# Will this change to a Trainium2 kernel pass its check?

The kernel runs 3 model parts in a row (tinyllama, hgrn, minicpm2) on the 8 cores of one Trainium2 chip. It is written with Tile and Bass and kept as a source tree under src/, which a build step joins into one file. The check builds it, runs it in the instruction-level simulator with the race detector on, and compares the outputs with a reference. The source before the change passes.

## The change

~~~diff
--- a/src/common/types.py
+++ b/src/common/types.py
@@ -1,7 +1,7 @@
 from concourse import mybir
 BF16, F32 = mybir.dt.bfloat16, mybir.dt.float32
 ALU, ACT, AX = mybir.AluOpType, mybir.ActivationFunctionType, mybir.AxisListType
-PE, SP = mybir.EngineType.PE, mybir.EngineType.SP
+PE, POOL = mybir.EngineType.PE, mybir.EngineType.Pool
 P = 128
 CORES = 8
 ALL = ("core_a", "core_b", "hbm")
--- a/src/hgrn/enter.py
+++ b/src/hgrn/enter.py
@@ -1,21 +1,21 @@
 from src.common import norms
 from src.common.exchange import ROWS
 from src.common.types import ACT
-def prepare(kit, c):
+def send(kit, c):
     nc = kit.nc
     y = kit.kept["t_y"][c]
     gy, sq = kit.take(f"h_gy{c}"), kit.take(f"h_sq0{c}")
-    nc.scalar.activation(sq[:], y[:], ACT.Square)
     for j in range(2):
         nc.vector.tensor_scalar_mul(gy[:, j, :], y[:, j, :], kit.vectors.col("h_g_a", j))
-    kit.kept["h_ready"] = (gy, sq)
-def send(kit, c):
-    (gy, sq), ss = kit.kept.pop("h_ready"), kit.take(f"h_ss0{c}")
+    nc.scalar.activation(sq[:], y[:], ACT.Square)
+    gy_all = kit.boxes.next(c)
+    kit.line.gather(gy_all, gy[:])
+    kit.kept["h_ready"] = (gy_all, sq)
+    return kit.line.last
+def send_sums(kit, c):
+    (gy_all, sq), ss = kit.kept.pop("h_ready"), kit.take(f"h_ss0{c}")
     norms.square_sums(kit, [sq[:, j, :] for j in range(2)], ss[:])
-    gy_all, ss_all = kit.boxes.next(c), kit.boxes.next_row(c)
-    kit.line.gather(gy_all, gy[:])
-    landed = kit.line.last
+    ss_all = kit.boxes.next_row(c)
     kit.line.gather(ss_all, ss[:], ROWS)
     kit.kept.setdefault("h_in", []).append((gy_all, ss_all))
-    return landed
 
--- a/src/schedule.py
+++ b/src/schedule.py
@@ -7,7 +7,7 @@
 from src.common.kit import Kit
 from src.common.outputs import Outputs
 from src.common.stream import Stream
-from src.common.types import PE
+from src.common.types import PE, POOL
 from src.hgrn import enter as h_enter
 from src.hgrn import ffn as h_ffn
 from src.hgrn import oproj as h_oproj
@@ -35,7 +35,7 @@
         arena = Arena(sbuf, plan)
         mail = boxes.Boxes(arena)
         kit = Kit(tc, tc.nc, ins, outs, arena, Banks(psum), Stream(tc), mail, Line(tc, mail.all()))
-        with tc.manual_schedule(engines={PE}):
+        with tc.manual_schedule(engines={PE, POOL}):
             first_loads(kit)
             first_layer(kit)
             second_layer(kit)
@@ -84,17 +84,19 @@
     tail = ahead.steps()
     steps.run(tail[:1])
     steps.run(t_ffn.down(kit, 0))
-    h_enter.prepare(kit, 0)
+    landed = h_enter.send(kit, 0)
     steps.run(tail[1:2])
-    ahead.release(h_enter.send(kit, 0))
-    steps.run(tail[2:])
+    h_enter.send_sums(kit, 0)
+    steps.run(tail[2:4])
+    ahead.release(landed)
+    steps.run(tail[4:])
     push(h_ffn.down_loads(kit) + m_cache.key_loads(kit) + m_qkv.loads(kit))
     steps.run(h_project.steps(kit, 0))
     h_oproj.send(kit, 0)
     steps.run(t_ffn.down(kit, 1))
-    h_enter.prepare(kit, 1)
+    h_enter.send(kit, 1)
     h_oproj.run(kit, 0)
-    h_enter.send(kit, 1)
+    h_enter.send_sums(kit, 1)
     m_cache.turn_keys(kit, Evac(kit.nc), range(0, 4))
     steps.run(h_project.steps(kit, 1))
     h_oproj.send(kit, 1)
~~~

## Review

The change splits the entry of the second layer into send and send_sums and adds the Pool engine to the manual schedule. The first question is what src/schedule.py lists as the order of steps around the changed lines.

~~~text
$ cat -n src/schedule.py | sed -n '25,104p'
25	from src.tinyllama import attention as t_attention
26	from src.tinyllama import embed as t_embed
27	from src.tinyllama import ffn as t_ffn
28	from src.tinyllama import oproj as t_oproj
29	from src.tinyllama import plan as t_plan
30	from src.tinyllama import qkv as t_qkv
31	from src.tinyllama import vectors as t_vectors
32	def run(tc, ins, outs):
33	    plan = [*consts.PLAN, *workspace.PLAN, *boxes.PLAN, *outputs.PLAN, *t_plan.PLAN, *h_plan.PLAN, *m_plan.PLAN]
34	    with tc.sbuf_pool(name="arena", bufs=1) as sbuf, tc.psum_pool(name="banks", bufs=1) as psum:
35	        arena = Arena(sbuf, plan)
36	        mail = boxes.Boxes(arena)
37	        kit = Kit(tc, tc.nc, ins, outs, arena, Banks(psum), Stream(tc), mail, Line(tc, mail.all()))
38	        with tc.manual_schedule(engines={PE}):
39	            first_loads(kit)
40	            first_layer(kit)
41	            second_layer(kit)
42	            third_layer(kit)
43	def first_loads(kit):
44	    push = kit.stream.push
45	    push(t_embed.loads(kit))
46	    kit.start()
47	    t_embed.small_loads(kit)
48	    push(t_qkv.loads(kit))
49	    kit.find_core()
50	    push(t_oproj.loads(kit))
51	def first_layer(kit):
52	    push = kit.stream.push
53	    t_embed.run(kit)
54	    t_qkv.double_key(kit)
55	    t_qkv.run(kit)
56	    late = t_ffn.loads(kit)
57	    push(late[:6])
58	    t_vectors.add(kit)
59	    h_vectors.add(kit)
60	    m_setup.vectors(kit)
61	    t_attention.start(kit)
62	    t_attention.scores(kit, 0)
63	    t_attention.scores(kit, 1)
64	    t_attention.mix(kit, 0)
65	    t_attention.scores(kit, 2)
66	    t_attention.mix(kit, 1)
67	    t_oproj.send(kit, 0)
68	    t_attention.mix(kit, 2)
69	    t_oproj.send(kit, 1)
70	    kit.vectors.finish()
71	    h_project.biases(kit)
72	    m_setup.matrices(kit)
73	    for c in range(COUNT):
74	        mark = t_oproj.run(kit, c)
75	    push(late[6:] + t_ffn.down_loads(kit), after=mark)
76	    wave = t_ffn.gate_up(kit, 0).wave_steps(4)
77	    steps.run(wave[:1])
78	    push(h_project.loads(kit) + h_oproj.loads(kit) + h_ffn.loads(kit))
79	    steps.run(wave[1:])
80	def second_layer(kit):
81	    push = kit.stream.push
82	    ahead = t_ffn.gate_up(kit, 1)
83	    ahead.block()
84	    tail = ahead.steps()
85	    steps.run(tail[:1])
86	    steps.run(t_ffn.down(kit, 0))
87	    h_enter.prepare(kit, 0)
88	    steps.run(tail[1:2])
89	    ahead.release(h_enter.send(kit, 0))
90	    steps.run(tail[2:])
91	    push(h_ffn.down_loads(kit) + m_cache.key_loads(kit) + m_qkv.loads(kit))
92	    steps.run(h_project.steps(kit, 0))
93	    h_oproj.send(kit, 0)
94	    steps.run(t_ffn.down(kit, 1))
95	    h_enter.prepare(kit, 1)
96	    h_oproj.run(kit, 0)
97	    h_enter.send(kit, 1)
98	    m_cache.turn_keys(kit, Evac(kit.nc), range(0, 4))
99	    steps.run(h_project.steps(kit, 1))
100	    h_oproj.send(kit, 1)
101	    push(m_cache.value_loads(kit))
102	    m_setup.blanks(kit)
103	    m_qkv.double(kit)
104	    steps.run(h_ffn.gate_up(kit, 0).steps())
~~~

The lines show prepare and send at 87 to 97, ahead.block at 83 and ahead.release at 89. The next question is how src/common/arena.py places tiles in bytes, and what born and dies mean there.

~~~text
$ cat -n src/common/arena.py | sed -n '1,75p'
1	from dataclasses import dataclass
2	from concourse import mybir
3	from src.common.chunks import COUNT
4	from src.common.epochs import INDEX
5	ALIGN = 64
6	LIMIT = 207 * 1024
7	SMALL = 1024
8	@dataclass(frozen=True)
9	class Buf:
10	    name: str
11	    shape: tuple
12	    dtype: object
13	    born: str
14	    dies: str
15	    @property
16	    def bytes(self):
17	        n = mybir.dt.size(self.dtype)
18	        for extent in self.shape[1:]:
19	            n *= extent
20	        return -(-n // ALIGN) * ALIGN
21	    def meets(self, other):
22	        return INDEX[self.born] <= INDEX[other.dies] and INDEX[other.born] <= INDEX[self.dies]
23	def each(name, shape, dtype, born, dies):
24	    return [Buf(f"{name}{c}", shape, dtype, born, dies) for c in range(COUNT)]
25	def fit(order):
26	    at, top, placed = {}, 0, []
27	    for b in order:
28	        spot = 0
29	        for lo, hi in sorted((at[p.name], at[p.name] + p.bytes) for p in placed if p.meets(b)):
30	            if spot + b.bytes <= lo:
31	                break
32	            spot = max(spot, hi)
33	        at[b.name] = spot
34	        top = max(top, spot + b.bytes)
35	        placed.append(b)
36	    return at, top
37	def pack(bufs, rounds=600):
38	    order = sorted(bufs, key=lambda b: (b.bytes < SMALL, INDEX[b.born] - INDEX[b.dies], -b.bytes))
39	    large = sum(b.bytes >= SMALL for b in bufs)
40	    at, top = fit(order)
41	    seed = 1
42	    for _ in range(rounds):
43	        if top <= LIMIT:
44	            break
45	        seed = (seed * 1103515245 + 12345) % 2**31
46	        i, j = seed // 7 % large, seed // 7919 % large
47	        trial = list(order)
48	        trial.insert(j, trial.pop(i))
49	        found = fit(trial)
50	        if found[1] <= top:
51	            order, (at, top) = trial, found
52	    assert top <= LIMIT, f"the plan needs {top} bytes a partition"
53	    return at
54	class Arena:
55	    def __init__(self, pool, bufs):
56	        self.pool, self.bufs, self.at = pool, {b.name: b for b in bufs}, pack(bufs)
57	        assert len(self.bufs) == len(bufs), "two buffers of one name"
58	    def take(self, name):
59	        b = self.bufs.pop(name)
60	        return self.pool.tile(list(b.shape), b.dtype, name=name, offset=self.at[name])
61	    def again(self, name):
62	        b = self.bufs[name]
63	        return self.pool.tile(list(b.shape), b.dtype, name=name, offset=self.at[name])
64	    def take_chunks(self, name, count):
65	        return [self.take(f"{name}{i}") for i in range(count)]
~~~

arena.py packs by born and dies. The hazards to look at are a box reused too early and engine order. The next question is which lines of src define or call block, release, steps and wave_steps, and where the class behind ahead lies.

~~~text
$ grep -rnE 'def (block|release|steps|wave_steps|down|gate_up|_\w+)|\.(block|release)\(|^class ' src
src/minicpm2/ffn.py:42:def down(kit, w_down, hid):
src/schedule.py:83:    ahead.block()
src/schedule.py:89:    ahead.release(h_enter.send(kit, 0))
src/common/kit.py:7:class Kit:
src/common/outputs.py:5:class Outputs:
src/common/outputs.py:6:    def __init__(self, kit):
src/common/arena.py:9:class Buf:
src/common/arena.py:54:class Arena:
src/common/arena.py:55:    def __init__(self, pool, bufs):
src/common/banks.py:4:class Banks:
src/common/banks.py:5:    def __init__(self, pool):
src/common/stream.py:6:class Load:
src/common/stream.py:9:class Stream:
src/common/stream.py:10:    def __init__(self, tc):
src/common/evac.py:1:class Evac:
src/common/evac.py:2:    def __init__(self, nc, pattern="va"):
src/common/evac.py:4:    def _next(self):
src/common/consts.py:15:class Consts:
src/common/consts.py:16:    def __init__(self, kit):
src/common/consts.py:34:class Vectors:
src/common/consts.py:35:    def __init__(self, kit):
src/common/weights.py:10:class Weights:
src/common/weights.py:11:    def __init__(self, kit, name, k, parts, tiles=None):
src/common/boxes.py:10:class Boxes:
src/common/boxes.py:11:    def __init__(self, arena):
src/common/exchange.py:7:class Line:
src/common/exchange.py:8:    def __init__(self, tc, boxes):
src/common/workspace.py:9:class Ring:
src/common/workspace.py:10:    def __init__(self, arena, *names):
src/common/glu.py:4:class GateUp:
src/common/glu.py:5:    def __init__(self, kit, feed, weights, tiles, factors, hid, box):
src/common/glu.py:8:    def steps(self):
src/common/glu.py:10:    def wave_steps(self, parts):
src/common/glu.py:46:    def block(self):
src/common/glu.py:48:    def release(self, after):
src/common/glu.py:55:class Down:
src/common/glu.py:56:    def __init__(self, kit, box, w_down, tiles, x1, out):
src/common/glu.py:58:    def steps(self):
src/common/norms.py:21:class Factors:
src/common/norms.py:22:    def __init__(self, kit, sums, col, out, width):
(49 lines in all)
~~~

The order of epochs decides arena.py lines 21 to 22. The next question is what src/hgrn/plan.py gives as born and dies of the tiles h_gy, h_sq0, h_ss0.

~~~text
$ cat -n src/hgrn/plan.py | sed -n '1,70p'
1	from src.common import weights
2	from src.common.arena import Buf, each
3	from src.common.chunks import HALF, HALVES, WIDTH
4	from src.common.types import BF16, CORES, F32, P
5	from src.hgrn.config import CH, CT, D, HID, HID_TILES, KT, OWN
6	SCRATCH = ("pre", "side", "keep", "lose", "feed")
7	PLAN = [
8	    *weights.bufs("h_w_yuf", KT, 3 * CH, 1, "t_attend", "h_mix"),
9	    Buf("h_w_o", (CT, 2 * CORES, OWN), BF16, "t_attend", "h_mix"),
10	    *weights.bufs("h_w_gate", KT, HID, 1, "t_attend", "h_ffn"),
11	    *weights.bufs("h_w_up", KT, HID, 1, "t_attend", "h_ffn"),
12	    *weights.bufs("h_w_down", CORES * len(HID_TILES), OWN, 1, "h_project", "h_close"),
13	    Buf("h_half_bias", (CT, 2), F32, "start", "h_mix"),
14	    *each("h_gy", (P, 2, WIDTH), BF16, "t_ffn1", "h_mix"),
15	    *each("h_sq0", (P, 2, WIDTH), BF16, "t_ffn1", "h_mix"),
16	    *each("h_ss0", (1, WIDTH), F32, "t_ffn1", "h_mix"),
17	    *each("h_rstd0_col", (HALF, HALVES), F32, "h_project", "h_mix"),
18	    *each("h_rstd0", (P, WIDTH), F32, "h_project", "h_mix"),
19	    *[Buf(f"h_{name}{m}", (CT, 3 if name == "pre" else 1, WIDTH), F32, "h_project", "h_mix") for m in range(2) for name in SCRATCH],
20	    *[b for m in range(2) for b in each(f"h_trail{m}_", (CT, 1, WIDTH), F32, "h_project", "h_mix")],
21	    *each("h_mixT", (CT, 2, WIDTH), BF16, "h_project", "h_mix"),
22	    *each("h_x1", (P, 2, WIDTH), F32, "h_mix", "h_close"),
23	    *each("h_sq", (P, 2, WIDTH), BF16, "h_mix", "h_ffn"),
24	    *each("h_gx", (P, 2, WIDTH), BF16, "h_mix", "h_ffn"),
25	    *each("h_ss", (1, WIDTH), F32, "h_mix", "h_ffn"),
26	    *each("h_rstd_col", (HALF, HALVES), F32, "h_ffn", "h_ffn"),
27	    *each("h_rstd", (P, WIDTH), F32, "h_ffn", "h_ffn"),
28	    *each("h_hid", (P, len(HID_TILES), WIDTH), BF16, "h_ffn", "h_close"),
29	    *each("h_y", (P, 2, WIDTH), BF16, "h_ffn", "m_close"),
30	]
~~~

The next question is what src/common/epochs.py gives as the order of the epochs.

~~~text
$ cat -n src/common/epochs.py | sed -n '1,60p'
1	ORDER = (
2	    "start",
3	    "t_qkv",
4	    "t_attend",
5	    "t_mix",
6	    "t_ffn",
7	    "t_ffn1",
8	    "h_project",
9	    "h_mix",
10	    "h_ffn",
11	    "h_close",
12	    "m_qkv",
13	    "m_attend",
14	    "m_mix",
15	    "m_ffn",
16	    "m_close",
17	    "end",
18	)
19	INDEX = {name: i for i, name in enumerate(ORDER)}
~~~

The plan keeps h_gy, h_sq0 and h_ss0 from t_ffn1 to h_mix. glu.py lines 46 and 48 define block and release. The next question is what they hold.

~~~text
$ cat -n src/common/glu.py | sed -n '1,80p'
1	from src.common import norms
2	from src.common.matmul import accumulate
3	from src.common.types import ACT, P
4	class GateUp:
5	    def __init__(self, kit, feed, weights, tiles, factors, hid, box):
6	        self.kit, self.feed, self.weights, self.tiles, self.factors, self.hid = kit, feed, weights, tiles, factors, hid
7	        self.box, self.after, self.held, self.blocked = box, None, [], False
8	    def steps(self):
9	        return [lambda i=i: self.tile(i) for i in range(len(self.tiles))]
10	    def wave_steps(self, parts):
11	        return [*[lambda n=n: self.wave(n, parts) for n in range(parts)], self.settle]
12	    def wave(self, n, parts):
13	        nc, t = self.kit.nc, self.hid.shape[-1]
14	        if n == 0:
15	            self.banks = [self.kit.bank("acc", [P, 2, t]) for _ in self.tiles]
16	            self.factors.sums()
17	        lo, hi = len(self.feed) * n // parts, len(self.feed) * (n + 1) // parts
18	        for ps, (first, m) in zip(self.banks, self.tiles):
19	            for at, (k, rows, x) in enumerate(self.feed[lo:hi], lo):
20	                for half, w in enumerate(self.weights):
21	                    nc.tensor.matmul(ps[0:m, half, :], w.at(k, first, m, rows), x, start=at == half == 0, stop=at == len(self.feed) - 1, skip_group_check=True)
22	        if n == 0:
23	            self.factors.spread()
24	    def settle(self):
25	        for i, ps in enumerate(self.banks):
26	            self.leave(i, ps)
27	    def tile(self, i):
28	        nc, (lo, m), t = self.kit.nc, self.tiles[i], self.hid.shape[-1]
29	        if i == 0:
30	            self.factors.sums()
31	        ps = self.kit.bank("acc", [P, 2, t])
32	        for half, w in enumerate(self.weights):
33	            accumulate(nc, ps[0:m, half, :], [(w.at(k, lo, m, rows), x) for k, rows, x in self.feed])
34	        if i == 0:
35	            self.factors.spread()
36	        self.leave(i, ps)
37	    def leave(self, i, ps):
38	        nc, m, t = self.kit.nc, self.tiles[i][1], self.hid.shape[-1]
39	        both, act = self.kit.glu_work(i)
40	        nc.vector.tensor_mul(both[0:m], ps[0:m], self.factors.out[0:m].unsqueeze(1).to_broadcast([m, 2, t]))
41	        nc.scalar.activation(act[0:m], both[0:m, 0, :], ACT.Silu)
42	        nc.vector.tensor_mul(self.hid[0:m, i, :], act[0:m], both[0:m, 1, :])
43	        if i % 2:
44	            self.held.append(i - 1)
45	            self.send()
46	    def block(self):
47	        self.blocked = True
48	    def release(self, after):
49	        self.after, self.blocked = after, False
50	        self.send()
51	    def send(self):
52	        while self.held and not self.blocked:
53	            i = self.held.pop(0)
54	            self.kit.line.gather(self.box[:, :, i : i + 2, :], self.hid[:, i : i + 2, :], after=self.after)
55	class Down:
56	    def __init__(self, kit, box, w_down, tiles, x1, out):
57	        self.kit, self.box, self.w, self.tiles, self.x1, self.out = kit, box, w_down, tiles, x1, out
58	    def steps(self):
59	        pairs = range(0, len(self.tiles), 2)
60	        return [*[lambda i=i: self.pair(i) for i in pairs], self.leave]
61	    def pair(self, first):
62	        nc, t, last = self.kit.nc, self.out.shape[-1], len(self.tiles)
63	        if first == 0:
64	            self.ps = self.kit.bank("acc", [P, 2, t])
65	        for r in range(self.box.shape[1]):
66	            for i in range(first, min(first + 2, last)):
67	                m = self.tiles[i][1]
68	                for j in range(2):
69	                    begin, end = first == r == i == j == 0, r == self.box.shape[1] - 1 and i == last - 1
70	                    lhsT = self.w.at(r * last + i, j * P, P, m)
71	                    nc.tensor.matmul(self.ps[:, j, :], lhsT, self.box[0:m, r, i, :], start=begin, stop=end, skip_group_check=True)
72	    def leave(self):
73	        self.kit.nc.vector.tensor_add(self.out, self.ps[:], self.x1)
~~~

The next question is how src/common/norms.py forms the sums of squares.

~~~text
$ cat -n src/common/norms.py | sed -n '1,60p'
1	from src.common.types import ACT, ALU, P
2	EPS = 1e-6
3	def token_factors(kit, x, junks, out, width):
4	    nc = kit.nc
5	    for j, tile in enumerate(x):
6	        if j % 2 == 0:
7	            nc.scalar.activation(junks[0], tile[:], ACT.Square, accum_out=out[:, j : j + 1])
8	        else:
9	            nc.vector.scalar_tensor_tensor(junks[1], tile[:], 1.0, tile[:], ALU.mult, ALU.mult, accum_out=out[:, j : j + 1])
10	    finish(kit, out, out, 1.0 / width)
11	def finish(kit, out, sums, scale):
12	    nc = kit.nc
13	    nc.vector.tensor_scalar(out, sums, scale, EPS, ALU.mult, ALU.add)
14	    nc.gpsimd.tensor_tensor(out, out, kit.consts.minus_half[0 : out.shape[0]].to_broadcast(list(out.shape)), ALU.pow)
15	def square_sums(kit, squares, row):
16	    nc = kit.nc
17	    ps = kit.bank("tr", [1, row.shape[-1]])
18	    for i, sq in enumerate(squares):
19	        nc.tensor.matmul(ps[:], kit.consts.ones_col[0 : sq.shape[0], :], sq, start=i == 0, stop=i == len(squares) - 1)
20	    nc.vector.tensor_copy(row, ps[:])
21	class Factors:
22	    def __init__(self, kit, sums, col, out, width):
23	        self.kit, self.part_sums, self.col, self.out, self.width = kit, sums, col, out, width
24	    def sums(self):
25	        kit, (n, parts) = self.kit, self.col.shape
26	        ps = kit.bank("tr", [n, parts])
27	        for i in range(parts):
28	            lhsT = self.part_sums[:, i * n : (i + 1) * n]
29	            kit.nc.tensor.matmul(ps[:, i : i + 1], lhsT, kit.consts.ones_rows[0 : lhsT.shape[0], 0:1], start=True, stop=True)
30	        finish(kit, self.col, ps[:], 1.0 / self.width)
31	    def spread(self):
32	        spread(self.kit, self.col, self.out)
33	def spread(kit, col, out):
34	    nc = kit.nc
35	    n, parts = col.shape
36	    ps = kit.bank("tr", [P, parts * n])
37	    for i in range(parts):
38	        nc.tensor.matmul(ps[:, i * n : (i + 1) * n], col[:, i : i + 1].to_broadcast([n, P]), kit.consts.ident_f32[0:n, 0:n], start=True, stop=True)
39	    nc.scalar.copy(out, ps[:])
~~~

The steps of the first feed forward layer feed the list tail. The next question is what src/tinyllama/ffn.py builds in gate_up and down, and which boxes it takes.

~~~text
$ cat -n src/tinyllama/ffn.py | sed -n '1,70p'
1	from src.common import glu, norms
2	from src.common.stream import Load
3	from src.common.types import CORES, P
4	from src.common.weights import Weights, rows, zipped
5	from src.tinyllama.config import D, GU_PARTS, HID_TILES, KT
6	def loads(kit):
7	    kit.kept["t_w_gu"] = pair = [Weights(kit, f"t_w_{name}", KT, GU_PARTS) for name in ("gate", "up")]
8	    return zipped(*[w.loads((0, rows(kit.ins[f"tinyllama_w_{name}"]))) for w, name in zip(pair, ("gate", "up"))])
9	def down_loads(kit):
10	    kit.kept["t_w_down"] = w = Weights(kit, "t_w_down", CORES * len(HID_TILES), 2)
11	    src = kit.ins["tinyllama_w_down"].rearrange("(r n) f -> n r f", r=CORES)
12	    out = []
13	    for part, tile in enumerate(w.tiles):
14	        by_core = tile[:].rearrange("p (r i) f -> p r i f", i=len(HID_TILES))
15	        cores = slice(part * CORES // 2, (part + 1) * CORES // 2)
16	        out.append(Load(tile, tuple((by_core[0:m, :, i, :], src[lo : lo + m, cores]) for i, (lo, m) in enumerate(HID_TILES))))
17	    return out
18	def gate_up(kit, c):
19	    gx_all, ss_all = kit.kept["t_feed"][c]
20	    rstd, hid = kit.take(f"t_rstd{c}"), kit.take(f"t_hid{c}")
21	    last, m = len(HID_TILES) - 1, HID_TILES[-1][1]
22	    kit.nc.gpsimd.memset(hid[m:P, last, :], 0.0)
23	    factors = norms.Factors(kit, ss_all, kit.take(f"t_rstd_col{c}"), rstd, D)
24	    feed = [(2 * r + j, P, gx_all[:, r, j, :]) for r in range(CORES) for j in range(2)]
25	    return glu.GateUp(kit, feed, kit.kept["t_w_gu"], HID_TILES, factors, hid, box(kit))
26	def box(kit):
27	    return kit.boxes.hidden(0, len(HID_TILES))
28	def down(kit, c):
29	    y = kit.take(f"t_y{c}")
30	    kit.kept.setdefault("t_y", []).append(y)
31	    return glu.Down(kit, box(kit), kit.kept["t_w_down"], HID_TILES, kit.kept["t_x1"][c][:], y[:]).steps()
~~~

glu.py line 54 gives each send of chunk 1 the after mark, and tinyllama/ffn.py line 26 gives both chunks one hidden box, so the mark guards it. The gather of h_gy1 now precedes h_oproj.run of chunk 0. The next question is what src/hgrn/oproj.py reads, sends and takes there.

~~~text
$ cat -n src/hgrn/oproj.py | sed -n '1,45p'
1	from src.common import norms
2	from src.common.exchange import ROWS
3	from src.common.matmul import accumulate
4	from src.common.stream import Load
5	from src.common.types import ACT, ALU, CORES, P
6	from src.common.weights import rows
7	from src.hgrn.config import CT, D, OWN
8	def loads(kit):
9	    kit.kept["h_w_o"] = w = kit.take("h_w_o")
10	    src = kit.ins["hgrn_w_o"][:, kit.own_clipped(OWN, D)]
11	    return [Load(w, ((w[:], rows(src, CT)),))]
12	def send(kit, c):
13	    got = kit.boxes.next(c)[0:CT]
14	    kit.line.gather(got, kit.kept["h_mixT"][c][:])
15	    kit.kept.setdefault("h_mix_all", []).append(got)
16	def run(kit, c):
17	    nc = kit.nc
18	    w, mix, y = kit.kept["h_w_o"], kit.kept["h_mix_all"][c], kit.kept["t_y"][c]
19	    t = mix.shape[-1]
20	    ps = kit.bank("acc", [P, 2, t])
21	    x1, sq, gx, ss = (kit.take(f"h_{name}{c}") for name in ("x1", "sq", "gx", "ss"))
22	    for j in range(2):
23	        accumulate(nc, ps[:, j, :], [(w[:, 2 * r + i, j * P : (j + 1) * P], mix[:, r, i, :]) for r in range(CORES) for i in range(2)])
24	    for j in range(2):
25	        nc.vector.scalar_tensor_tensor(x1[:, j, :], ps[:, j, :], kit.vectors.col("h_b_o", j), y[:, j, :], ALU.add, ALU.add)
26	        nc.vector.tensor_scalar_mul(gx[:, j, :], x1[:, j, :], kit.vectors.col("h_g_m", j))
27	    nc.scalar.activation(sq[:], x1[:], ACT.Square)
28	    gx_all, ss_all = kit.boxes.next(c), kit.boxes.next_row(c)
29	    kit.line.gather(gx_all, gx[:])
30	    norms.square_sums(kit, [sq[:, j, :] for j in range(2)], ss[:])
31	    kit.line.gather(ss_all, ss[:], ROWS)
32	    kit.kept.setdefault("h_x1", []).append(x1)
33	    kit.kept.setdefault("h_feed", []).append((gx_all, ss_all))
~~~

Pool is now held to the written order, so long-lived Pool work of later layers matters. The next question is what src/schedule.py lists from h_oproj.send of chunk 1 on.

~~~text
$ cat -n src/schedule.py | sed -n '98,150p'
98	    m_cache.turn_keys(kit, Evac(kit.nc), range(0, 4))
99	    steps.run(h_project.steps(kit, 1))
100	    h_oproj.send(kit, 1)
101	    push(m_cache.value_loads(kit))
102	    m_setup.blanks(kit)
103	    m_qkv.double(kit)
104	    steps.run(h_ffn.gate_up(kit, 0).steps())
105	    h_oproj.run(kit, 1)
106	    steps.run(h_ffn.down(kit, 0))
107	    m_cache.turn_keys(kit, Evac(kit.nc), range(4, 12))
108	    steps.run(h_ffn.gate_up(kit, 1).steps())
109	    push(m_oproj.loads(kit) + m_ffn.loads(kit))
110	    steps.run(h_ffn.down(kit, 1))
111	def third_layer(kit):
112	    m_qkv.enter(kit)
113	    done = Outputs(kit)
114	    toks = [[done.turn(layer, c, kit.kept[name][c]) for c in range(COUNT)] for layer, name in enumerate(("t_y", "h_y"))]
115	    m_qkv.run(kit)
116	    m_attention.scores(kit)
117	    for c in range(COUNT):
118	        for i in range(2):
119	            done.store(c, i, toks[0][c], kit.outs[0])
120	    m_attention.mix(kit)
121	    m_oproj.run(kit)
122	    for c in range(COUNT):
123	        for i in range(2):
124	            done.store(c, i, toks[1][c], kit.outs[1])
125	    m_ffn.run(kit)
126	    m_close.run(kit)
~~~

Line 102 blanks and line 103 double precede h_oproj.run of chunk 1 at line 105. The next question is the epochs of the tiles that Pool writes there, in the minicpm2 plan.

~~~text
$ grep -rnE . src/minicpm2/plan.py
1:from src.common import weights
2:from src.common.arena import Buf
3:from src.common.types import BF16, CORES, F32, P
4:from src.minicpm2.config import B, CACHE_PARTS, D, E, G, HEADS, HID, HID_TILES, KT, PAIRS, PAST, POS_TILES
5:ROW = PAST + 1
6:QKV = G * 2 * E + 2 * E + E
7:PLAN = [
8:    *weights.bufs("m_k_sb", B, POS_TILES * E, CACHE_PARTS, "h_project", "h_ffn"),
9:    Buf("m_v_sb", (P, B, POS_TILES * E), BF16, "h_ffn", "m_attend"),
10:    Buf("m_kT", (P, PAIRS, ROW), BF16, "h_mix", "m_attend"),
11:    Buf("m_w_once", (P, KT, (G + 2) * E), BF16, "h_mix", "h_ffn"),
12:    Buf("m_w_qkv", (P, KT, QKV), BF16, "h_ffn", "m_qkv"),
13:    Buf("m_w_o", (E, G, D), BF16, "h_ffn", "m_mix"),
14:    *weights.bufs("m_w_gate", KT, HID, 1, "h_close", "m_ffn"),
15:    *weights.bufs("m_w_up", KT, HID, 1, "h_close", "m_ffn"),
16:    Buf("m_w_down", (P, HID_TILES, D), BF16, "h_close", "m_ffn"),
17:    Buf("m_rot", (P, P), BF16, "start", "m_qkv"),
18:    Buf("m_pick", (P, E), BF16, "start", "m_mix"),
19:    Buf("m_spread", (B, HEADS), BF16, "start", "m_attend"),
20:    Buf("m_qb", (P, (PAIRS + 1) * HEADS), BF16, "h_ffn", "m_attend"),
21:    Buf("m_sq", (P, KT, B), BF16, "m_qkv", "m_ffn"),
22:    Buf("m_xg", (P, KT, B), F32, "m_qkv", "m_qkv"),
23:    Buf("m_h", (P, KT, B), BF16, "m_qkv", "m_qkv"),
24:    Buf("m_rstd_col", (B, 1), F32, "m_qkv", "m_qkv"),
25:    Buf("m_rstd", (P, B), F32, "m_qkv", "m_qkv"),
26:    Buf("m_raw", (P, G + 1, B), BF16, "m_qkv", "m_qkv"),
27:    Buf("m_v_new", (B, 2, E), BF16, "m_qkv", "m_attend"),
28:    Buf("m_v_rep", (HEADS, P), BF16, "m_qkv", "m_attend"),
29:    Buf("m_p", (HEADS, ROW), BF16, "m_attend", "m_attend"),
30:    Buf("m_top", (HEADS, 1), F32, "m_attend", "m_attend"),
31:    Buf("m_sum", (HEADS, 1), F32, "m_attend", "m_attend"),
32:    Buf("m_pT", (P, POS_TILES + 3, HEADS), BF16, "m_attend", "m_attend"),
33:    Buf("m_diag", (HEADS, 2, HEADS), BF16, "h_ffn", "m_attend"),
34:    Buf("m_halves", (P, HEADS), BF16, "m_attend", "m_mix"),
35:    Buf("m_mix", (E, B, G), BF16, "m_mix", "m_mix"),
36:    Buf("m_part", (P, KT, B), BF16, "m_mix", "m_ffn"),
37:    Buf("m_x1", (P, KT, B), F32, "m_mix", "m_close"),
38:    Buf("m_gx", (P, KT, B), BF16, "m_ffn", "m_ffn"),
39:    Buf("m_sq2", (P, KT, B), BF16, "m_ffn", "m_ffn"),
40:    Buf("m_rstd2", (B, 1), F32, "m_ffn", "m_ffn"),
(48 lines in all)
~~~

minicpm2/plan.py lines 12, 20 and 33 showed m_w_qkv, m_qb and m_diag born in h_ffn. The next question is which tiles the blanks and the doubling write, and from which buffers, in src/minicpm2/setup.py and qkv.py.

~~~text
$ grep -rnE 'take\(|memset|for name|def |gpsimd' src/minicpm2
src/minicpm2/close.py:4:def run(kit):
src/minicpm2/close.py:6:    y, tok = kit.take("m_y"), kit.take("m_y_tok")
src/minicpm2/setup.py:3:def vectors(kit):
src/minicpm2/setup.py:4:    for name in ("g_a", "g_m"):
src/minicpm2/setup.py:6:    for name in ("cos", "sin"):
src/minicpm2/setup.py:8:def matrices(kit):
src/minicpm2/setup.py:10:    rot, pick, spread = kit.take("m_rot"), kit.take("m_pick"), kit.take("m_spread")
src/minicpm2/setup.py:16:def blanks(kit):
src/minicpm2/setup.py:17:    for name in ("m_qb", "m_diag"):
src/minicpm2/setup.py:18:        tile = kit.kept[name] = kit.take(name)
src/minicpm2/setup.py:19:        kit.nc.gpsimd.memset(tile[:], 0.0)
src/minicpm2/attention.py:4:def scores(kit):
src/minicpm2/attention.py:11:    p, pT, top, total = (kit.take(f"m_{name}") for name in ("p", "pT", "top", "sum"))
src/minicpm2/attention.py:21:def mix(kit):
src/minicpm2/attention.py:39:    halves = kit.kept["m_halves"] = kit.take("m_halves")
src/minicpm2/attention.py:43:def two(flat, a, b):
src/minicpm2/ffn.py:9:def loads(kit):
src/minicpm2/ffn.py:10:    gate, up = (Weights(kit, f"m_w_{name}", KT, 1) for name in ("gate", "up"))
src/minicpm2/ffn.py:11:    w_down = kit.take("m_w_down")
src/minicpm2/ffn.py:13:    kit.nc.gpsimd.memset(w_down[0:SKIP, HID_TILES - 1, :], 0.0)
src/minicpm2/ffn.py:20:def run(kit):
src/minicpm2/ffn.py:24:    gx, sq, col, rstd = kit.take("m_gx"), kit.take("m_sq2"), kit.take("m_rstd2"), kit.take("m_rstd_t")
src/minicpm2/ffn.py:30:    both, act, hid = kit.take("m_both"), kit.take("m_act"), kit.take("m_hid")
src/minicpm2/ffn.py:42:def down(kit, w_down, hid):
src/minicpm2/ffn.py:44:    last, got = kit.take("m_last"), kit.boxes.next(0, B, KT)
src/minicpm2/cache.py:5:def source(kit, which):
src/minicpm2/cache.py:7:def key_loads(kit):
src/minicpm2/cache.py:10:def value_loads(kit):
src/minicpm2/cache.py:11:    kit.kept["m_v_sb"] = tile = kit.take("m_v_sb")
src/minicpm2/cache.py:13:def turn_keys(kit, evac, pairs=range(PAIRS)):
src/minicpm2/cache.py:17:        kT = kit.kept["m_kT"] = kit.take("m_kT")
src/minicpm2/qkv.py:9:def loads(kit):
src/minicpm2/qkv.py:10:    kit.kept["m_w_once"] = once = kit.take("m_w_once")
src/minicpm2/qkv.py:11:    q, k, v = (rows(kit.ins[f"minicpm2_w_{name}"]) for name in "qkv")
src/minicpm2/qkv.py:14:def double(kit):
src/minicpm2/qkv.py:15:    once, w = kit.kept.pop("m_w_once"), kit.take("m_w_qkv")
src/minicpm2/qkv.py:19:        kit.nc.gpsimd.tensor_copy(twice[:, :, :, d, :], heads)
src/minicpm2/qkv.py:20:    kit.nc.gpsimd.tensor_copy(w[:, :, Q + K :], once[:, :, (G + 1) * E :])
src/minicpm2/qkv.py:22:def enter(kit):
src/minicpm2/qkv.py:26:def run(kit):
(52 lines in all)
~~~

setup.py line 19 and qkv.py lines 19 and 20 write m_qb, m_diag and m_w_qkv on Pool. h_w_o dies in h_mix yet is read at line 105. The values of WIDTH, hgrn HID and the workspace plan were not shown, so the offsets are only likely. The question left is whether Pool, held to the written order, stops at m_setup.blanks before h_oproj.run of chunk 1.

## Verdict

1. The change splits the entry, delays ahead.release past tail[2:4], and makes Pool keep the written order; before, schedule.py line 38 listed PE alone.
2. Hidden box: both chunks share it (tinyllama/ffn.py 26-27). The mark is still line.last of the gather of h_gy0, whose source needs down(0); glu.py 54 passes it to each later send. Closed.
3. Weightiest: lines 102-103 of schedule.py put Pool writes of m_qb, m_diag and m_w_qkv (born h_ffn) before line 105, where PE reads h_w_o (dies h_mix). arena.py 21-22 lets them share bytes. First fit likely puts m_qb or m_diag on h_w_o. Unread sizes leave this open, weighed as likely.
4. Previously Pool could run line 104's power (norms.py 14) first. Now the memset waits for h_w_o, the power waits behind the memset, PE's spread in gate_up(0) likely waits for the power, and PE's h_oproj.run(1) stands behind that spread. The cycle closes. Result: deadlock.

Forecast: deadlock.

## The check

~~~text
tile_stack_tinyllama_hgrn_minicpm2.py: 46 modules, 1445 lines
E   concourse.bass_interp.DeadlockException: Deadlock detected!
E   Tile m_w_gate.0_2417 (needed by I-3188, InstRemoteWaitInc from src/common/stream.py:17) is waiting for a slot of tag 'offset=84032 bytes=11520 bufs=1 align_bytes=32' of pool 'arena' (bufs=1); live tiles on the bytes of that tag's free slots: h_w_gate.0_866, h_w_up.0_867.
E   Tile m_w_o_2416 (needed by I-3183, InstRemoteWaitInc from src/common/stream.py:17) is waiting for a slot of tag 'offset=107072 bytes=9216 bufs=1 align_bytes=32' of pool 'arena' (bufs=1); live tiles on the bytes of that tag's free slots: h_w_o_865.
E   Tile m_w_up.0_2418 (needed by I-3193, InstRemoteWaitInc from src/common/stream.py:17) is waiting for a slot of tag 'offset=95552 bytes=11520 bufs=1 align_bytes=32' of pool 'arena' (bufs=1); live tiles on the bytes of that tag's free slots: h_w_up.0_867.
E   Tile m_qb_1923 (needed by I-1924, InstMemset from src/minicpm2/setup.py:19) is waiting for a slot of tag 'offset=116288 bytes=1888 bufs=1 align_bytes=32' of pool 'arena' (bufs=1); live tiles on the bytes of that tag's free slots: h_w_o_865.
E   If tiles on the same bytes must be live at the same time, give one of them other bytes, for example with offset= or a larger ring window.
Core 0 deadlocked waiting for tile slot m_w_gate.0_2417 (space=SB, bytes=1474560, tag=Some("offset=84032 bytes=11520 bufs=1 align_bytes=32_arena_95")) in I-3188
Core 0 deadlocked waiting for tile slot m_w_o_2416 (space=SB, bytes=1179648, tag=Some("offset=107072 bytes=9216 bufs=1 align_bytes=32_arena_95")) in I-3183
Core 0 deadlocked waiting for tile slot m_w_up.0_2418 (space=SB, bytes=1474560, tag=Some("offset=95552 bytes=11520 bufs=1 align_bytes=32_arena_95")) in I-3193
Core 0 deadlocked waiting for tile slot m_qb_1923 (space=SB, bytes=241664, tag=Some("offset=116288 bytes=1888 bufs=1 align_bytes=32_arena_95")) in I-1924
(cores stuck: [0]; every core's waits and its program are in check.log)
1 failed
~~~

## Finding the cause

The message confirmed that the memset of m_qb waits for bytes of h_w_o; the Pool step that then blocks PE was only likely. This is to find whether h_ffn.gate_up of chunk 0 builds norm factors and so needs the Pool power of norms.py line 14.

~~~text
$ cat -n src/hgrn/ffn.py | sed -n '1,30p'
1	from src.common import glu, norms
2	from src.common.stream import Load
3	from src.common.types import CORES, P
4	from src.common.weights import Weights, rows, zipped
5	from src.hgrn.config import D, HID_TILES, KT, OWN, OWNERS
6	def loads(kit):
7	    kit.kept["h_w_gu"] = pair = [Weights(kit, f"h_w_{name}", KT, 1) for name in ("gate", "up")]
8	    return zipped(*[w.loads((0, rows(kit.ins[f"hgrn_w_m{name}"]))) for w, name in zip(pair, ("gate", "up"))])
9	def down_loads(kit):
10	    tile = kit.take("h_w_down.0")
11	    kit.kept["h_w_down"] = Weights(kit, "h_w_down", CORES * len(HID_TILES), 1, [tile])
12	    return [Load(tile, ((tile[:], rows(kit.ins["hgrn_w_mdown"][:, kit.own_clipped(OWN, D)])),))]
13	def gate_up(kit, c):
14	    gx_all, ss_all = kit.kept["h_feed"][c]
15	    rstd, hid = kit.take(f"h_rstd{c}"), kit.take(f"h_hid{c}")
16	    factors = norms.Factors(kit, ss_all[0:OWNERS, :], kit.take(f"h_rstd_col{c}"), rstd, D)
17	    feed = [(k, P, gx_all[:, k // 2, k % 2, :]) for k in range(KT)]
18	    return glu.GateUp(kit, feed, kit.kept["h_w_gu"], HID_TILES, factors, hid, box(kit, c))
19	def box(kit, c):
20	    return kit.boxes.hidden(c * len(HID_TILES), len(HID_TILES))
21	def down(kit, c):
22	    y = kit.take(f"h_y{c}")
23	    kit.kept.setdefault("h_y", []).append(y)
24	    return glu.Down(kit, box(kit, c), kit.kept["h_w_down"], HID_TILES, kit.kept["h_x1"][c][:], y[:]).steps()
~~~

The verdict left the place of the other two Pool-written tiles, m_diag and m_w_qkv, unsettled. This is to find which HID and HID_TILES src/hgrn/config.py gives, since HID helps set where h_w_o starts.

~~~text
$ cat -n src/hgrn/config.py | sed -n '1,20p'
1	from src.common.types import ALL
2	D = 1536
3	KT = 12
4	OWNERS = 6
5	OWN = 256
6	CH = 192
7	CT = 96
8	HID = 512
9	HID_TILES = tuple((i * 128, 128) for i in range(4))
10	SHIFT = 1.5
11	SHARDS = {
12	    "hgrn_w_y": (None, ALL),
13	    "hgrn_w_u": (None, ALL),
14	    "hgrn_b_u": (ALL,),
15	    "hgrn_w_f": (None, ALL),
16	    "hgrn_b_f": (ALL,),
17	    "hgrn_w_mgate": (None, ALL),
18	    "hgrn_w_mup": (None, ALL),
19	}
~~~

The message lists four tiles waiting, m_qb among them, and neither m_diag nor m_w_qkv. This is to find whether check.log mentions m_diag, m_w_qkv, m_w_down or h_w_o anywhere else.

~~~text
$ grep -rnE 'm_diag|m_w_qkv|m_w_down|h_w_o' check.log
10425:I-876:  SP DMACopy out=[sym_ap(h_w_o_865), R64[SP_bcreg0_lo:SP_bcreg0_hi]] in=[sym_ap(hgrn_w_o), R64[SP_bcreg0_lo:SP_bcreg0_hi]] queue=qSPDynamicHW mode=Copy oob_is_err=True cce_op=AluOpType.bypass single_packet=False ant_dge_precooked=True  update:S[stream19]+=16 layer=timed_kernel
10466:I-2435:  SP DMACopy out=[sym_ap(m_w_down_2419)] in=[sym_ap(minicpm2_w_down)] queue=qSPDynamicHW mode=Copy oob_is_err=True cce_op=AluOpType.bypass single_packet=False ant_dge_precooked=True  update:S[stream8]+=16 layer=timed_kernel
10467:I-2436:  SP DMACopy out=[sym_ap(m_w_down_2419)] in=[sym_ap(minicpm2_w_down)] queue=qSPDynamicHW mode=Copy oob_is_err=True cce_op=AluOpType.bypass single_packet=False ant_dge_precooked=True  update:S[stream8]+=16 layer=timed_kernel
10484:E   Tile m_w_o_2416 (needed by I-3183, InstRemoteWaitInc from src/common/stream.py:17) is waiting for a slot of tag 'offset=107072 bytes=9216 bufs=1 align_bytes=32' of pool 'arena' (bufs=1); live tiles on the bytes of that tag's free slots: h_w_o_865.
10486:E   Tile m_qb_1923 (needed by I-1924, InstMemset from src/minicpm2/setup.py:19) is waiting for a slot of tag 'offset=116288 bytes=1888 bufs=1 align_bytes=32' of pool 'arena' (bufs=1); live tiles on the bytes of that tag's free slots: h_w_o_865.
~~~

setup.py lines 17 to 19 write m_qb and m_diag. This is to find which lines of src use those tiles or m_w_qkv afterwards, so that a later place for the memsets still precedes each use.

~~~text
$ grep -rnE 'm_qb|m_diag|m_w_qkv|blanks\(' src
src/minicpm2/setup.py:16:def blanks(kit):
src/minicpm2/setup.py:17:    for name in ("m_qb", "m_diag"):
src/minicpm2/plan.py:12:    Buf("m_w_qkv", (P, KT, QKV), BF16, "h_ffn", "m_qkv"),
src/minicpm2/plan.py:20:    Buf("m_qb", (P, (PAIRS + 1) * HEADS), BF16, "h_ffn", "m_attend"),
src/minicpm2/plan.py:33:    Buf("m_diag", (HEADS, 2, HEADS), BF16, "h_ffn", "m_attend"),
src/minicpm2/attention.py:6:    qb, kT = kit.kept.pop("m_qb"), kit.kept.pop("m_kT")
src/minicpm2/attention.py:12:    diag = kit.kept.pop("m_diag")
src/minicpm2/qkv.py:15:    once, w = kit.kept.pop("m_w_once"), kit.take("m_w_qkv")
src/minicpm2/qkv.py:21:    kit.kept["m_w_qkv"] = w
src/minicpm2/qkv.py:28:    x, w = kit.kept["m_x"], kit.kept.pop("m_w_qkv")
src/minicpm2/qkv.py:49:    nc, qb, kT = kit.nc, kit.kept["m_qb"], kit.kept["m_kT"]
src/schedule.py:104:    m_setup.blanks(kit)
~~~

The last lines showed m_setup.blanks called from one line, schedule.py 104, and the use of m_qb, m_diag and m_w_qkv in qkv.py run and attention.py, after the second layer. hgrn/ffn.py line 16 builds the norm factors. Does the build pass once Pool's writes of those tiles are written behind h_oproj.run of chunk 1?

The build's message names m_qb, whose memset at setup.py line 19 waits for the bytes at offset 116288, where h_w_o still lives. The last reader of h_w_o is PE in h_oproj.run(kit, 1), written after m_setup.blanks and h_ffn.gate_up of chunk 0. With POOL added to manual_schedule, the power of norms.py line 14 for gate_up stays behind the memset; PE's spread waits for that power, and PE keeps h_oproj.run(kit, 1) behind the spread. The cycle never opens. Before, Pool could issue the power first. m_diag and m_w_qkv are also born in h_ffn and written by Pool at that place; the message shows no offset for them, so both calls move.

~~~diff
--- a/src/schedule.py
+++ b/src/schedule.py
@@ -101,10 +101,10 @@
     steps.run(h_project.steps(kit, 1))
     h_oproj.send(kit, 1)
     push(m_cache.value_loads(kit))
+    steps.run(h_ffn.gate_up(kit, 0).steps())
+    h_oproj.run(kit, 1)
     m_setup.blanks(kit)
     m_qkv.double(kit)
-    steps.run(h_ffn.gate_up(kit, 0).steps())
-    h_oproj.run(kit, 1)
     steps.run(h_ffn.down(kit, 0))
     m_cache.turn_keys(kit, Evac(kit.nc), range(4, 12))
     steps.run(h_ffn.gate_up(kit, 1).steps())
~~~

The build likely orders the kernel: PE's last read of h_w_o is then written ahead of the Pool writes of m_qb, m_diag and m_w_qkv, so none of these holds up the power for gate_up of chunk 0. The run on 8 cores likely passes, with Pool still in the manual schedule.

~~~text
tile_stack_tinyllama_hgrn_minicpm2.py: 46 modules, 1445 lines
Relative error of output 0 in the simulator: 4.725e-03
Relative error of output 1 in the simulator: 6.318e-03
Relative error of output 2 in the simulator: 6.105e-03
1 passed
~~~

The fix was run again with one part left out at a time (lines of the changed kernel):
- src/schedule.py:104: needed; without it: E   IndexError: list index out of range
- src/schedule.py:106: needed; without it: E   KeyError: 'h_rstd0'

## Why

With POOL added to manual_schedule in src/schedule.py, Pool kept the written order. The memset of m_qb (setup.py line 19) waited for bytes on which h_w_o was live, as the build's message names. PE's last matmuls on h_w_o, in h_oproj.run(kit, 1), were written behind h_ffn.gate_up of chunk 0, whose spread needs Pool's power (norms.py line 14), written behind that memset. Tile's scheduler reported the deadlock at the build. With blanks and double written after h_oproj.run(kit, 1), the check passed. Both calls changed place together, so the runs do not isolate the share of m_qkv.double; the link through the power is read from the source.

In these runs, blanks written ahead of h_oproj.run(kit, 1) passed with PE alone listed and failed with POOL added, while blanks written after it passed with both listed.

Read before the verdict: src/schedule.py:25-104, src/common/arena.py:1-75, src/hgrn/plan.py:1-70, src/common/epochs.py:1-60, src/common/glu.py:1-80, src/common/norms.py:1-60, src/tinyllama/ffn.py:1-70, src/hgrn/oproj.py:1-45, src/schedule.py:98-150.
